# Will this change to a Trainium2 kernel pass its check?

The kernel runs 4 model parts in a row (deberta, fastc, griffin, zamba) on the 8 cores of one Trainium2 chip. It is written with Tile and Bass and kept as a source tree under src/, which a build step joins into one file. The check builds it, runs it in the instruction-level simulator with the race detector on, and compares the outputs with a reference. The source before the change passes.

## The change

~~~diff
--- a/src/common/export.py
+++ b/src/common/export.py
@@ -3,8 +3,8 @@
 def rows(k, index, n, f):
     buf = k.nc.dram_tensor(f"root_out{index}", [CORES * n, f], BF)[:, :]
     return Part(buf, lambda r: buf[r * n : (r + 1) * n, :])
-def columns(k, index, a, f):
-    buf = k.nc.dram_tensor(f"root_out{index}", [a * 128, CORES * f], BF)[:, :]
+def columns(k, index, a, f, part=0):
+    buf = k.nc.dram_tensor(f"root_out{index}_{part}", [a * 128, CORES * f], BF)[:, :]
     parts = buf.rearrange("(a p) f -> p a f", p=128)
     return Part(buf, lambda r: parts[:, :, r * f : (r + 1) * f])
 def tile(k, name, f):
--- a/src/griffin/channels.py
+++ b/src/griffin/channels.py
@@ -6,12 +6,12 @@
         every = k.t[f"g_{key}{h}"] = k.sb(f"g_{key}all", [128, KR, HALF])
         names |= {f"{key}_main{h}": every[:, :8, :], f"{key}_extra{h}": every[:, 8:, :]}
     return names
-def expect(k, root, **more):
+def expect(k, **more):
     names = channel_tiles(k, "t")
     for h in range(2):
         k.t[f"g_hall{h}"], k.t[f"g_ss{h}"], k.t[f"g_got{h}"] = k.sb("g_hall", [128, KD, HALF]), k.sb("g_ss8", [8, HALF], F32), k.sb("g_got", [128, KD, HALF])
         names |= {f"hall{h}": k[f"g_hall{h}"][:], f"ss{h}": k[f"g_ss{h}"][:], f"got{h}": k[f"g_got{h}"][:]}
-    k.open(root, **names, **more)
+    k.open(**names, **more)
 def post_main(k, key, half, tile):
     k.window.post(f"{key}_main{half}", tile[:], repeat="R p t -> S p R t")
 def post_extra(k, key, half, tile):
--- a/src/griffin/inproj.py
+++ b/src/griffin/inproj.py
@@ -5,8 +5,8 @@
 from src.common.taps import convolve
 from src.griffin import channels
 from src.griffin.config import BLOCK, EPS, EXT, HALF, KB, MAIN, OWN, PAD, TOKENS
-def expect(k):
-    k.open(h=k.sb("g_h", [128, KB // 2, 2 * 768])[:], rs=k.sb("g_rs", [1, 768], F32)[:], **channels.channel_tiles(k, "u"))
+def expect(k, root):
+    k.open(root, h=k.sb("g_h", [128, KB // 2, 2 * 768])[:], rs=k.sb("g_rs", [1, 768], F32)[:], **channels.channel_tiles(k, "u"))
 def gather(k):
     nc, y1 = k.nc, k["y1"]
     y1T, sq, ss = k.sb("g_y1T", [128, KB // 2, OWN, 2]), k.sb("g_ysq", [OWN, BLOCK]), k.sb("ln_mv", [128, 2], F32)
--- a/src/griffin/mlp.py
+++ b/src/griffin/mlp.py
@@ -21,15 +21,19 @@
         k.nc.scalar.activation(out=gl[:], in_=t[:], func=AF.Gelu_apprx_tanh)
     def unit(self, m):
         self.k.nc.vector.tensor_tensor(out=self.hid[:, m, :], in0=self.ps[m, 1][:], in1=self.gl[m][:], op=ALU.mult)
-    def rest(self, between):
+    def gated(self, first, second=lambda: None):
         self.product(0, 1)
         self.gate(0)
-        for m in (1, 2):
-            self.product(m, 0)
-            self.unit(m - 1)
-            self.product(m, 1)
-            self.gate(m)
-        between()
+        self.product(1, 0)
+        first()
+        self.unit(0)
+        self.product(1, 1)
+        self.gate(1)
+        self.product(2, 0)
+        self.unit(1)
+        self.product(2, 1)
+        self.gate(2)
+        second()
         self.unit(2)
     def down(self):
         k, w, hid, part = self.k, self.k.stream.get("g_down"), self.hid, self.k.sb("g_part", [128, KD, HALF])
@@ -43,10 +47,10 @@
     add_up(k, ps[:], k[f"g_got{half}"])
     k.nc.vector.tensor_tensor(out=y[:], in0=ps[:], in1=k[f"g_rb{half}"][:], op=ALU.mult)
     k.nc.vector.tensor_tensor(out=y2T[:, here], in0=y[:], in1=k["g_x1"][:, here], op=ALU.add)
-def rows(k):
-    ps, out = k.ps(5, [128, 4, 128], BF), k.sb("g_rows", [128, 4, 128])
-    for a in range(4):
-        k.nc.tensor.transpose(ps[:, a, :], k["y2T"][:, a * 128 : (a + 1) * 128], k["ident"][:])
+def rows(k, half):
+    ps, out = k.ps(5, [128, 2, 128], BF), k.sb("g_rows", [128, 2, 128])
+    for a in range(2):
+        k.nc.tensor.transpose(ps[:, a, :], k["y2T"][:, half * HALF + a * 128 : half * HALF + (a + 1) * 128], k["ident"][:])
     k.nc.vector.tensor_copy(out=out[:], in_=ps[:])
     return out
 
--- a/src/griffin/plan.py
+++ b/src/griffin/plan.py
@@ -18,7 +18,7 @@
         s("g_x1", 2 * ROW, "g.out", "z.out"), s("g_x1g", HROW, "g.out", "g.mlp", copies=2), s("g_hall", KD * HROW, "g.proj", "g.end", copies=2),
         s("g_ss8", 2 * HROW, "g.proj", "g.end", copies=2), s("g_got", KD * HROW, "g.proj", "z.ssd", copies=2),
         s("g_t", 2 * HROW, "g.mlp", "g.end", copies=2), s("g_gl", 2 * HROW, "g.mlp", "g.end", copies=2),
-        s("g_hid", MH * HROW, "g.mlp", "z.in", copies=2), s("g_part", KD * HROW, "g.down", "z.in", copies=2), s("g_y", 2 * HROW, "g.end", "z.ssd", copies=2), s("y2T", ROW, "g.end", "z.out"), s("g_rows", ROW, "z.ssd", "z.out"),
+        s("g_hid", MH * HROW, "g.mlp", "z.in", copies=2), s("g_part", KD * HROW, "g.down", "z.in", copies=2), s("g_y", 2 * HROW, "g.end", "z.ssd", copies=2), s("y2T", ROW, "g.end", "z.out"), s("g_rows", HROW, "z.proj", "z.out", copies=2),
     ]
     out += [s("g_" + n, 2 * HROW, "g.gate", "g.scan", copies=2) for n in ("thr", "thi", "keep", "q", "iu")] + [s("g_trail", 2 * HROW, "g.gate", "g.scan", copies=4)]
     out += Columns.spans("g_cols", 26, "d.out", "f.ffn1", "g.end")
--- a/src/griffin/recurrent.py
+++ b/src/griffin/recurrent.py
@@ -37,12 +37,14 @@
     dve.tensor_scalar(out=iu[1][e], in0=thi[1], scalar1=1.0, scalar2=None, op0=ALU.add)
     dve.tensor_tensor(out=iu[1][e], in0=iu[1][e], in1=ucs[1][e], op=ALU.mult)
     dve.scalar_tensor_tensor(out=iu[0][:], in0=thi[0][:], scalar=1.0, in1=ucs[0][:], op0=ALU.add, op1=ALU.mult)
+    sends = []
     for i, (n, post) in enumerate(zip(part, (channels.post_main, channels.post_extra))):
         start = k["g_trails"][i][:n, HALF - 1 :] if half else 0.0
         dve.tensor_tensor(out=iu[i][:n], in0=iu[i][:n], in1=q[i][:n], op=ALU.mult)
         dve.tensor_tensor_scan(out=trail[i][:n], data0=keep[i][:n], data1=iu[i][:n], initial=start, op0=ALU.mult, op1=ALU.add)
         ts = k.sb("g_ts", [128, HALF])
         dve.tensor_tensor(out=ts[:n], in0=trail[i][:n], in1=sides[i][:n], op=ALU.mult)
-        post(k, "t", half, ts)
+        sends.append(lambda post=post, ts=ts: post(k, "t", half, ts))
     k.t["g_trails"] = trail
+    return sends
 
--- a/src/schedule.py
+++ b/src/schedule.py
@@ -71,7 +71,8 @@
     z_inputs.fold_weights(k)
     f_conv.run(k)
     k.stream.advance("f.ffn2")
-    g_inproj.expect(k)
+    k.t["y1_root"] = y1 = export.rows(k, 1, 96, 512)
+    g_inproj.expect(k, y1)
     f_ffn.second(k, lambda: g_inputs.fold_weights(k))
     f_tail.run(k)
 def griffin(k):
@@ -80,34 +81,38 @@
     k.idle(5)
     warm.keep(k, 4, 6)
     g_inproj.residual(k)
+    k.window.deliver(k["y1"][:])
+    export.store(k, 1, k["y1_root"])
     parts = [g_inproj.project(k, half) for half in range(2)]
     warm.keep(k, 7, 7)
-    y1 = export.rows(k, 1, 96, 512)
-    g_channels.expect(k, y1, **z_inproj.destinations(k))
+    g_channels.expect(k, **z_inproj.destinations(k))
     k.stream.advance("g.gate", k["g_u1"][0:1, 0, 0:16])
     k.table(AF.Exp)
     sums = [g_recurrent.gates(k, half, banks) for half, banks in enumerate(((0, 1, 2), (3, 6, 7)))]
-    for half in range(2):
-        g_recurrent.scan(k, half, sums[half], *parts[half])
+    sends = [g_recurrent.scan(k, half, sums[half], *parts[half]) for half in range(1)]
+    for send in sends[0]:
+        send()
+    sends.append(g_recurrent.scan(k, 1, sums[1], *parts[1]))
     k.table(rms.ROOT)
     warm.keep(k, 3, 12)
     g_output.send_squares(k, 0, g_output.project(k, 0, 10))
-    squares = g_output.project(k, 1, 4)
+    for send in sends[1]:
+        send()
     k.stream.advance("g.mlp", k["g_hall0"][0:1, 0, 0:16])
     k.t["g_hiddens"] = hiddens = [g_mlp.Hidden(k, half, banks) for banks in [Banks(k, [0, 1, 2, 3])] for half in range(2)]
     hiddens[0].product(0, 0)
     hiddens[0].norm()
-    g_output.send_squares(k, 1, squares)
-    k.window.deliver(k["y1"][:])
-    export.store(k, 1, y1)
-    hiddens[0].rest(lambda: hiddens[1].product(0, 0))
+    squares = []
+    hiddens[0].gated(lambda: squares.append(g_output.project(k, 1, 0)))
+    g_output.send_squares(k, 1, squares[0])
     k.table(rms.ROOT)
     hiddens[0].down()
     hiddens[1].norm()
 def zamba(k):
-    y2, y3 = export.columns(k, 2, 4, 128), [export.tile(k, "y3_all", 256) for _ in range(2)]
+    y2, y3 = [export.columns(k, 2, 2, 128, half) for half in range(2)], [export.tile(k, "y3_all", 256) for _ in range(2)]
     last = k["g_hiddens"][1]
-    last.rest(lambda: k.idle(2))
+    last.product(0, 0)
+    last.gated(lambda: None, lambda: k.idle(2))
     k.table(rms.ROOT)
     z_inproj.prepare(k)
     g_mlp.finish(k, 0)
@@ -120,8 +125,10 @@
             z_inproj.residual(k)
             k.stream.advance("z.proj", k["z_h"][0:1, 0, 0:16])
         if i == 3:
-            z_output.expect(k, y2, *y3)
+            z_output.expect(k, *y2, *y3)
             z_ssd.token_columns(k)
+            k.window.deliver(g_mlp.rows(k, 0)[:])
+            export.store(k, 2, y2[0])
     z_inproj.project(k, behind)
     z_ssd.scaled_values(k)
     z_ssd.products(k)
@@ -137,13 +144,13 @@
     z_output.project(k, 0, mixes[0][1])
     for t in range(2):
         z_output.send_squares(k, t, squares[t])
-    k.window.deliver(g_mlp.rows(k)[:])
-    export.store(k, 2, y2)
     k.table(rms.ROOT)
     z_output.project(k, 1, mixes[1][1])
+    k.window.deliver(g_mlp.rows(k, 1)[:], 1)
+    export.store(k, 2, y2[1], 256)
     z_output.residual_rows(k)
     for t in range(2):
-        k.window.deliver(z_output.finish(k, t)[:], 1 + t)
+        k.window.deliver(z_output.finish(k, t)[:], 2 + t)
         export.store(k, 3, y3[t], 128 * t)
     k.window.close()
 def run(tc, ins, outs):
~~~

## Review

The diff moves the export of y1 and of half 0 of y2 earlier and that of half 1 of y2 later, delays sends of t, and reorders griffin and zamba. Which files make up src/, so that the window, the plan and the export code can be located?

~~~text
$ wc -l src/*
     1 src/NAME
   206 src/build.py
    65 src/common/arena.py
    44 src/common/columns.py
    23 src/common/consts.py
    24 src/common/counts.py
    36 src/common/exchange.py
    15 src/common/export.py
    29 src/common/fold.py
    35 src/common/kit.py
    30 src/common/matmul.py
    42 src/common/mlp.py
    57 src/common/norms.py
    21 src/common/pipeline.py
    33 src/common/rms.py
   119 src/common/softmax.py
    53 src/common/stream.py
     8 src/common/taps.py
    34 src/common/vectors.py
    12 src/common/warm.py
    39 src/deberta/attention.py
    15 src/deberta/config.py
    51 src/deberta/inputs.py
    20 src/deberta/mlp.py
    21 src/deberta/output.py
    40 src/deberta/plan.py
    43 src/deberta/qkv.py
    31 src/fastc/attention.py
     9 src/fastc/config.py
    47 src/fastc/conv.py
    24 src/fastc/ffn.py
    56 src/fastc/inputs.py
     8 src/fastc/output.py
    58 src/fastc/plan.py
    60 src/fastc/qkv.py
     8 src/fastc/tail.py
    18 src/griffin/channels.py
    13 src/griffin/config.py
    63 src/griffin/inproj.py
    32 src/griffin/inputs.py
    51 src/griffin/mlp.py
    17 src/griffin/output.py
    58 src/griffin/plan.py
    47 src/griffin/recurrent.py
     9 src/main.py
   161 src/schedule.py
    13 src/zamba/config.py
    83 src/zamba/inproj.py
    48 src/zamba/inputs.py
    29 src/zamba/output.py
    40 src/zamba/plan.py
    69 src/zamba/ssd.py
  2168 total
~~~

The listing gave schedule.py 161 lines. In which order do griffin and zamba issue their posts, deliveries and stores before the change?

~~~text
$ cat -n src/schedule.py | sed -n '81,160p'
81	    warm.keep(k, 4, 6)
82	    g_inproj.residual(k)
83	    parts = [g_inproj.project(k, half) for half in range(2)]
84	    warm.keep(k, 7, 7)
85	    y1 = export.rows(k, 1, 96, 512)
86	    g_channels.expect(k, y1, **z_inproj.destinations(k))
87	    k.stream.advance("g.gate", k["g_u1"][0:1, 0, 0:16])
88	    k.table(AF.Exp)
89	    sums = [g_recurrent.gates(k, half, banks) for half, banks in enumerate(((0, 1, 2), (3, 6, 7)))]
90	    for half in range(2):
91	        g_recurrent.scan(k, half, sums[half], *parts[half])
92	    k.table(rms.ROOT)
93	    warm.keep(k, 3, 12)
94	    g_output.send_squares(k, 0, g_output.project(k, 0, 10))
95	    squares = g_output.project(k, 1, 4)
96	    k.stream.advance("g.mlp", k["g_hall0"][0:1, 0, 0:16])
97	    k.t["g_hiddens"] = hiddens = [g_mlp.Hidden(k, half, banks) for banks in [Banks(k, [0, 1, 2, 3])] for half in range(2)]
98	    hiddens[0].product(0, 0)
99	    hiddens[0].norm()
100	    g_output.send_squares(k, 1, squares)
101	    k.window.deliver(k["y1"][:])
102	    export.store(k, 1, y1)
103	    hiddens[0].rest(lambda: hiddens[1].product(0, 0))
104	    k.table(rms.ROOT)
105	    hiddens[0].down()
106	    hiddens[1].norm()
107	def zamba(k):
108	    y2, y3 = export.columns(k, 2, 4, 128), [export.tile(k, "y3_all", 256) for _ in range(2)]
109	    last = k["g_hiddens"][1]
110	    last.rest(lambda: k.idle(2))
111	    k.table(rms.ROOT)
112	    z_inproj.prepare(k)
113	    g_mlp.finish(k, 0)
114	    z_inproj.gather(k)
115	    last.down()
116	    k.idle(len(k.jobs))
117	    def behind(i):
118	        if i == 0:
119	            z_ssd.split_run(k)
120	            z_inproj.residual(k)
121	            k.stream.advance("z.proj", k["z_h"][0:1, 0, 0:16])
122	        if i == 3:
123	            z_output.expect(k, y2, *y3)
124	            z_ssd.token_columns(k)
125	    z_inproj.project(k, behind)
126	    z_ssd.scaled_values(k)
127	    z_ssd.products(k)
128	    z_ssd.spreads(k)
129	    z_ssd.fades(k)
130	    def link(h):
131	        if h < 2:
132	            z_ssd.links(k, *((0, 1), (1, 3))[h])
133	    z_inproj.gates(k, link)
134	    mixes = [z_ssd.mix(k, t) for t in range(2)]
135	    g_mlp.finish(k, 1)
136	    squares = [z_ssd.squares(k, t, ps) for t, (ps, _) in enumerate(mixes)]
137	    z_output.project(k, 0, mixes[0][1])
138	    for t in range(2):
139	        z_output.send_squares(k, t, squares[t])
140	    k.window.deliver(g_mlp.rows(k)[:])
141	    export.store(k, 2, y2)
142	    k.table(rms.ROOT)
143	    z_output.project(k, 1, mixes[1][1])
144	    z_output.residual_rows(k)
145	    for t in range(2):
146	        k.window.deliver(z_output.finish(k, t)[:], 1 + t)
147	        export.store(k, 3, y3[t], 128 * t)
148	    k.window.close()
149	def run(tc, ins, outs):
150	    k = Kit(tc, ins, outs)
151	    with ExitStack() as stack:
152	        spans = consts.spans(STAGES[0], STAGES[-1]) + warm.spans(STAGES[0], STAGES[-1]) + mlp.spans("d.mlp", "f.ffn2") + d_plan.spans() + f_plan.spans() + g_plan.spans() + z_plan.spans()
153	        loads = d_plan.loads(k.ins) + f_plan.loads(k.ins) + g_plan.loads(k) + z_plan.loads(k)
154	        k.arena = Arena(tc, stack, spans + [load.span() for load in loads], STAGES)
155	        k.stream, k.counts = Stream(k, loads, STAGES), CountSets(k)
156	        stack.enter_context(tc.manual_schedule())
157	        consts.build(k)
158	        load_inputs(k)
159	        fastc(k, deberta(k))
160	        griffin(k)
~~~

The listing gave exchange.py 36 lines. How are windows opened, posted to, delivered and closed there?

~~~text
$ cat -n src/common/exchange.py | sed -n '1,36p'
1	from concourse import mybir
2	from concourse.libnrt import PhysicalAddress, get_dma_mask_from_physical, logical_to_physical_core_id
3	CORES = 8
4	GROUPS = [list(range(CORES))]
5	ROOT_ENGINES = 4
6	def route_to_root(arm):
7	    rank = arm.logical % CORES
8	    root = logical_to_physical_core_id(arm.logical - rank, arm.node_id_4, trn_type="TRN2")
9	    free = get_dma_mask_from_physical(arm.pa.phys, root)
10	    usable = [e for e in range(16) if free >> e & 1]
11	    first = rank * ROOT_ENGINES
12	    mask = sum(1 << usable[(first + i) % len(usable)] for i in range(ROOT_ENGINES))
13	    return rank, PhysicalAddress.from_phys(root), mask
14	class Part:
15	    def __init__(self, buf, place, src=None):
16	        self.buf, self.place, self.src = buf, place, src
17	class Window:
18	    def __init__(self, kit, dsts, roots=()):
19	        self.kit, self.dsts, self.roots = kit, dsts, roots
20	        outs = [*dsts.values()] + [root.buf for root in roots]
21	        self.block = kit.tc.collective(replica_groups=GROUPS, shared_outs=outs, sems=len(outs))
22	        self.cc = self.block.__enter__()
23	        self.sems = dict(zip([*dsts, *range(len(roots))], self.cc.sems))
24	    def post(self, name, src, **pattern):
25	        cc, dst, sem = self.cc, self.dsts[name], self.sems[name]
26	        inc = cc.remote_dma_broadcast_einops(dst, src, remote_sem=sem, **pattern)
27	        cc.wait_inc(sem, inc, acquire=[dst])
28	    def deliver(self, src, i=0):
29	        cc, root, sem = self.cc, self.roots[i], self.sems[i]
30	        for arm in self.kit.tc.SwitchCoreId([mybir.EngineType.Pool]):
31	            rank, pa, mask = route_to_root(arm)
32	            cc.remote_dma(root.place(rank), src, remote_sem=sem, pid=pa.pnc, routing_id=pa.rid, dma_engine_mask=mask)
33	            if rank == 0:
34	                cc.wait_inc(sem, CORES * ROOT_ENGINES, acquire=[root.buf])
35	    def close(self):
36	        self.block.__exit__(None, None, None)
~~~

The exchange code gave each destination and each root its own semaphore from the block. How does arena.py place spans and copies?

~~~text
$ cat -n src/common/arena.py | sed -n '1,65p'
1	import random
2	from concourse import bass
3	SBUF_BYTES = 192 * 1024
4	BANK_BYTES = 2048
5	BANKS = 8
6	ALIGN = 32
7	TRIES = 400
8	class Span:
9	    def __init__(self, name, nbytes, first, last=None, copies=1):
10	        self.name, self.first, self.last, self.copies = name, first, last or first, copies
11	        self.nbytes = -(-nbytes // ALIGN) * ALIGN
12	def lay_out(spans, stages):
13	    at = {s: i for i, s in enumerate(stages)}
14	    named = {}
15	    for s in spans:
16	        one = named.setdefault(s.name, (s.nbytes, s.copies, []))
17	        assert one[:2] == (s.nbytes, s.copies) and at[s.first] <= at[s.last], s.name
18	        one[2].append((at[s.first], at[s.last]))
19	    def size(item):
20	        return item[1][0] * item[1][1]
21	    def life(item):
22	        return sum(b - a + 1 for a, b in item[1][2])
23	    seed = random.Random(1)
24	    for _ in range(TRIES):
25	        by_size, by_life, noise = seed.uniform(0.5, 2.5), seed.uniform(0, 3), seed.uniform(0, 1)
26	        order = sorted(named.items(), key=lambda x: -(size(x) ** by_size) * life(x) ** by_life * seed.uniform(1 - noise / 2, 1 + noise))
27	        plan, peak = place(order)
28	        if peak <= SBUF_BYTES:
29	            return plan
30	    use = [sum(size(item) for item in named.items() if any(a <= i <= b for a, b in item[1][2])) // 1024 for i in range(len(stages))]
31	    raise AssertionError(f"no plan fits: KB used by stage are {dict(zip(stages, use))}")
32	def place(items):
33	    placed, plan = [], {}
34	    for name, (nbytes, copies, lives) in items:
35	        size = nbytes * copies
36	        busy = sorted((o, o + n) for o, n, other in placed if any(x <= b and a <= y for a, b in lives for x, y in other))
37	        off = 0
38	        for lo, hi in busy:
39	            if off + size <= lo:
40	                break
41	            off = max(off, hi)
42	        placed.append((off, size, lives))
43	        plan[name] = (off, nbytes, copies)
44	    return plan, max(o + n for o, n, _ in placed)
45	class Arena:
46	    def __init__(self, tc, stack, spans, stages):
47	        self.plan = lay_out(spans, stages)
48	        self.turn = {}
49	        self.sbuf = stack.enter_context(tc.tile_pool(name="arena", bufs=1))
50	        self.psum = stack.enter_context(tc.tile_pool(name="banks", bufs=1, space=bass.MemoryType.PSUM))
51	    def sb(self, name, shape, dtype):
52	        off, nbytes, copies = self.plan[name]
53	        i = self.turn.get(name, 0)
54	        self.turn[name] = i + 1
55	        return self.sbuf.tile(shape, dtype, name=f"{name}_{i}", tag=f"{name}_{i}", offset=off + nbytes * (i % copies))
56	    def ps(self, bank, shape, dtype):
57	        i = self.turn["bank"] = self.turn.get("bank", 0) + 1
58	        return self.psum.tile(shape, dtype, name=f"ps{i}", tag=f"ps{i}", offset=bank * BANK_BYTES)
59	class Banks:
60	    def __init__(self, kit, banks, width=1):
61	        self.kit, self.banks, self.width, self.i = kit, banks, width, 0
62	    def take(self, shape, dtype):
63	        bank = self.banks[self.i % len(self.banks)]
64	        self.i += 1
65	        return self.kit.ps(bank, shape, dtype)
~~~

The diff moves g_output.project of half 1 into the MLP of half 0. Which PSUM banks and tiles does griffin/output.py use?

~~~text
$ cat -n src/griffin/output.py | sed -n '1,17p'
1	from src.common import rms, warm
2	from src.common.kit import ALU, F32
3	from src.common.matmul import accumulate
4	from src.griffin.config import HALF, KR, TOKENS
5	def project(k, half, dummies):
6	    every, nc, cols, w, here = k[f"g_t{half}"], k.nc, k["g_cols_"], k.stream.get("g_wo"), slice(half * HALF, (half + 1) * HALF)
7	    x1 = k["g_x1"] if half else k.sb("g_x1", [128, TOKENS], F32)
8	    ps = k.ps(6, [128, HALF], F32)
9	    accumulate(nc, ps[:], [(w[:, c, :], every[:, c, :]) for c in range(KR)])
10	    warm.keep(k, 4, dummies)
11	    x1g = k.sb("g_x1g", [128, HALF])
12	    nc.vector.scalar_tensor_tensor(out=x1[:, here], in0=ps[:], scalar=cols.at("b_o"), in1=k["g_x"][:, here], op0=ALU.add, op1=ALU.add)
13	    nc.vector.tensor_scalar(out=x1g[:], in0=x1[:, here], scalar1=cols.at("g_m"), scalar2=None, op0=ALU.mult)
14	    k.window.post(f"hall{half}", x1g[:], repeat="R p t -> S p R t")
15	    return rms.squares(k, "g", x1[:, here])
16	def send_squares(k, half, sq):
17	    k.window.post(f"ss{half}", rms.add_squares(k, "g", 7, sq)[:], repeat="R p t -> S (R p) t")
~~~

The diff places rows of half 0 on bank 5 inside the behind hook of z_inproj.project. Which PSUM banks hold live products there, and which engines run around hook 3?

~~~text
$ cat -n src/zamba/inproj.py | sed -n '1,80p'
1	from src.common import rms
2	from src.common.arena import Banks
3	from src.common.kit import AF, ALU, F32, ds
4	from src.common.matmul import accumulate
5	from src.common.taps import convolve
6	from src.zamba.config import BLOCK, CH, EPS, HEADS, KB, PAD, STATE, TILES, TOKENS
7	def destinations(k):
8	    return {"z_h": k.sb("z_h", [128, KB, TOKENS])[:], "z_ss": k.sb("z_ss8", [8, TOKENS], F32)[:]}
9	def gather(k):
10	    own = k["y2T"][:, :TOKENS]
11	    k.window.post("z_h", own, repeat="R p t -> S p R t")
12	    k.window.post("z_ss", rms.add_squares(k, "z", 7, rms.squares(k, "z", own, True))[:], repeat="R p t -> S (R p) t")
13	def residual(k):
14	    k.nc.gpsimd.tensor_copy(out=k.sb("z_x", [128, 2, TOKENS])[:], in_=k["z_h"][:, ds((k.rank("gpsimd") % 4) * 2, 2), :])
15	def product(k, bank, at, n):
16	    ps = bank.take([128, TOKENS], F32)
17	    accumulate(k.nc, ps[:n], [(k["z_wf"][:, f, at : at + n], k["z_h"][:, f, :]) for f in range(KB)])
18	    return ps
19	def prepare(k):
20	    k.nc.gpsimd.memset(k.sb("z_u", [128, TILES, TOKENS + PAD + 1])[:, :, :PAD], 0.0)
21	def project(k, between):
22	    nc, u, uc = k.nc, k["z_u"], k.sb("z_uc", [128, TILES, TOKENS])
23	    banks, conv, taken = k.t.setdefault("z_banks", Banks(k, [0, 1, 2, 3])), Banks(k, [4, 5]), {}
24	    small = product(k, banks, 2 * CH + 2 * STATE, HEADS)
25	    rb = rms.inverse(k, "z", 6, k["z_ss8"], BLOCK, EPS)
26	    sums = [product(k, banks, CH + i * 128, 128) for i in range(2)]
27	    dt = step_sizes(k, small, rb)
28	    k.table(AF.Exp)
29	    def leave(i):
30	        nc.vector.tensor_tensor(out=u[:, i, PAD : PAD + TOKENS], in0=sums[i][:], in1=rb[:], op=ALU.mult)
31	    def silu(i):
32	        ps, th = taken[i]
33	        nc.vector.scalar_tensor_tensor(out=uc[:, i, :], in0=th[:], scalar=1.0, in1=ps[:], op0=ALU.add, op1=ALU.mult)
34	    leave(0)
35	    for i in range(TILES):
36	        if i + 2 < TILES:
37	            sums.append(product(k, banks, CH + (i + 2) * 128, 128))
38	        if i + 1 < TILES:
39	            leave(i + 1)
40	        if i == 0:
41	            running_sums(k, dt)
42	        ps, th = taken[i] = conv.take([128, TOKENS], F32), k.sb("z_ct", [128, TOKENS], F32)
43	        convolve(k, ps[:], k["z_diag"][:, i], u[:, i], TOKENS)
44	        nc.scalar.activation(out=th[:], in_=ps[:], func=AF.Tanh)
45	        if i:
46	            silu(i - 1)
47	        between(i)
48	    silu(TILES - 1)
49	def gate(k, h):
50	    nc, gz, gzo = k.nc, k["z_gz"], k["z_gzo"]
51	    t, th = k.sb("z_t", [128, 2, 128], F32), k.sb("z_th", [128, 2, 128], F32)
52	    ps = product(k, k["z_banks"], h * 128, 128)
53	    nc.vector.scalar_tensor_tensor(out=t[:], in0=ps[:].rearrange("p (a t) -> p a t", a=2), scalar=0.5, in1=k["z_rb"][:].rearrange("p (a t) -> p a t", a=2), op0=ALU.mult, op1=ALU.mult)
54	    nc.scalar.activation(out=th[:], in_=t[:], func=AF.Tanh)
55	    def rest():
56	        nc.vector.scalar_tensor_tensor(out=gz[:, :, h, :], in0=th[:], scalar=1.0, in1=t[:], op0=ALU.add, op1=ALU.mult)
57	        gain = k["z_cols_"].at("g_o", h)
58	        if h % 2:
59	            nc.scalar.activation(out=gzo[:, :, h, :], in_=gz[:, :, h, :], func=AF.Copy, scale=gain)
60	        else:
61	            nc.gpsimd.tensor_scalar(out=gzo[:, :, h, :], in0=gz[:, :, h, :], scalar1=gain, scalar2=1.0, op0=ALU.mult, op1=ALU.mult)
62	    return rest
63	def gates(k, between):
64	    k.sb("z_gz", [128, 2, HEADS, 128], F32)
65	    k.sb("z_gzo", [128, 2, HEADS, 128], F32)
66	    rest = None
67	    for h in range(HEADS):
68	        after = gate(k, h)
69	        if rest:
70	            rest()
71	        between(h)
72	        rest = after
73	    rest()
74	def step_sizes(k, ps, rb):
75	    dt, da = (k.sb("z_dt", [HEADS, TOKENS], F32) for _ in range(2))
76	    k.nc.vector.tensor_tensor(out=da[:], in0=ps[:HEADS], in1=rb[:HEADS], op=ALU.mult)
77	    k.nc.scalar.activation(out=dt[:], in_=da[:], func=AF.Softplus, bias=k["z_cols_"].at("dt_bias"), scale=1.0)
78	    return dt
79	def running_sums(k, dt):
80	    da, run = (k.sb("z_dt", [HEADS, TOKENS], F32) for _ in range(2))
~~~

arena.py line 58 gives each PSUM tile a fixed bank offset, and zamba/inproj.py lines 23 and 42 give conv banks 4 and 5 in turn; no line read tells how Tile handles overlap. Hazards named: bank 5 of taken[3] against rows of half 0; g_tall, g_x and g_wo read after stage g.mlp. What do the docs say of releases and slots?

~~~text
$ grep -rnE '[Rr]elease|deadlock|offset=' docs
(library or docs, not printed)
~~~

The search in docs/ pointed to lines 48 to 65 of programming-models/02-tile.md for tile offsets and line 246 for releases that depend on all accessors. What happens to an earlier tile used after a later tile takes its bytes?

~~~text
$ cat -n docs/trainium-docs/programming-models/02-tile.md | sed -n '46,68p'
(library or docs, not printed)
~~~

zamba/inproj.py line 35 loops over TILES, which line 6 imports from zamba/config.py. What are TILES, HEADS and the other sizes there, so that the count of loop rounds after hook 3 is known?

~~~text
$ cat -n src/zamba/config.py | sed -n '1,13p'
1	TOKENS, D, BLOCK, INNER, STATE = 256, 2048, 1024, 4096, 128
2	HEADS, HD = 4, 128
3	CH = HEADS * HD
4	KB = BLOCK // 128
5	TILES = HEADS + 2
6	COLS = 2 * CH + 2 * STATE + HEADS
7	FT = D // 128
8	TAPS, PAD = 4, 3
9	EPS = 1e-5
10	STAGES = ["z.in", "z.proj", "z.conv", "z.ssd", "z.out", "z.end"]
11	ALL = ("core_a", "core_b", "hbm")
12	SPEC = {"zamba_w_z": (None, ALL), "zamba_w_dt": (None, ALL), "zamba_w_o": (ALL, None)}
13	SPEC |= {f"zamba_{v}": (ALL,) for v in ("dt_bias", "a_log", "skip", "g_o")}
~~~

zamba/config.py line 2 gives HEADS 4, so TILES is 6: rounds 0 to 3 take banks 4, 5, 4, 5, and silu(3) reads bank 5 in round 4, after hook 3. By 02-tile.md line 48, on tiles placed with offset=, a tile's first write waits for the last use of the tiles written before it on its bytes. Does manual_schedule keep the written order of each engine?

~~~text
$ grep -rnE manual_schedule docs/trainium-docs/programming-models/02-tile.md
(library or docs, not printed)
~~~

g_output.project of half 1 reads g_tall, g_x and g_wo and would now follow the g.mlp advance. Which spans and loads in src/ begin at g.mlp and so could lie on those bytes?

~~~text
$ grep -rnE '"g\.(out|mlp|down)"' src
src/griffin/config.py:10:STAGES = ["g.in", "g.proj", "g.gate", "g.scan", "g.out", "g.mlp", "g.down", "g.end"]
src/griffin/plan.py:13:        s("g_h", KB * 768 * 2, "f.ffn2", "g.proj"), s("g_x", ROW, "g.proj", "g.out"), s("g_cb", 8, "f.ffn1", "g.proj"), s("g_bt", 4, "f.ffn1"),
src/griffin/plan.py:17:        s("g_uall", KR * HROW, "f.ffn2", "g.gate", copies=2), s("g_ts", HROW, "g.scan", "g.out", copies=4), s("g_tall", KR * HROW, "g.proj", "g.out", copies=2),
src/griffin/plan.py:18:        s("g_x1", 2 * ROW, "g.out", "z.out"), s("g_x1g", HROW, "g.out", "g.mlp", copies=2), s("g_hall", KD * HROW, "g.proj", "g.end", copies=2),
src/griffin/plan.py:20:        s("g_t", 2 * HROW, "g.mlp", "g.end", copies=2), s("g_gl", 2 * HROW, "g.mlp", "g.end", copies=2),
src/griffin/plan.py:21:        s("g_hid", MH * HROW, "g.mlp", "z.in", copies=2), s("g_part", KD * HROW, "g.down", "z.in", copies=2), s("g_y", 2 * HROW, "g.end", "z.ssd", copies=2), s("y2T", ROW, "g.end", "z.out"), s("g_rows", ROW, "z.ssd", "z.out"),
src/griffin/plan.py:25:    return out + rms.spans("g", HALF, "g.out", "z.ssd", 2)
src/griffin/plan.py:55:        whole("g_wo", [128, KR, 128], tiles("w_o"), "f.out", "g.out"), whole("g_gate", [128, KD, HID], tiles("w_mgate"), "f.ffn2", "g.end"),
src/griffin/plan.py:57:        whole("g_down", [128, MH, D], tiles("w_mdown"), "g.mlp", "z.in"),
src/schedule.py:96:    k.stream.advance("g.mlp", k["g_hall0"][0:1, 0, 0:16])
src/zamba/plan.py:37:        Load("z_z", [128, 2 * KB, CH], [((every,) * 3, z)], "g.mlp", "z.ssd"),
~~~

02-tile.md line 184 says that without an engine list each engine issues in written order, and the region opens at schedule.py line 156. The stage search showed g_t, g_gl, g_hid, g_down and z_z starting at g.mlp, beyond the end of g_tall, g_x and g_wo. Does the cycle on bank 5 stop the changed kernel?

## Verdict

1. The change moves the rows of half 0 from after z_output.project into hook 3 of z_inproj.project, still on PSUM bank 5.
2. Before, silu(TILES - 1) had ended the convolutions ahead of that allocation.
3. TILES is 6 (zamba/config.py 2, 5) and conv alternates banks 4 and 5 (zamba/inproj.py 23, 42), so taken[3] is on bank 5. Hook 3 (line 47) runs before silu(3), which round 4 issues on nc.vector (lines 33, 46).
4. The transposes of rows write bank 5, so they wait for the last use of taken[3], silu(3) (02-tile.md line 48). The vector copy of rows waits for the transposes and stands ahead of silu(3). Manual order (schedule.py 156; 02-tile.md 184) forbids a swap: vector copy, transposes and silu(3) form a cycle.
5. Second risk, open: half 1 of g_output.project reads g_tall, g_x and g_wo, whose spans end at g.out, after g_down, z_z, g_hid, g_t and g_gl begin at g.mlp (griffin/plan.py 13, 17, 20, 21, 55, 57; zamba/plan.py 37). Offsets were not computed; some overlaps could give a similar cycle.
6. Closed: roots 0 to 3 match deliver indices (exchange.py 23, 29). Open: window closing and Pool waits, and whether the new g_rows span fits.
7. Step 4 weighs most and fires: deadlock.

Forecast: deadlock.

## The check

~~~text
tile_stack_deberta_fastc_griffin_zamba.py: 50 modules, 2026 lines
E   concourse.bass_interp.DeadlockException: Deadlock detected!
E   Tile ps199_4415 (needed by I-4417, InstMatmult from src/griffin/mlp.py:53) is waiting for a slot of tag 'ps199' (without tag= or offset=, a tile's tag is its name) of pool 'banks' (bufs=1); live tiles on the bytes of that tag's free slots: ps197_4393.
E   If tiles on the same bytes must be live at the same time, give one of them other bytes, for example with offset= or a larger ring window.
Core 0 deadlocked waiting for tile slot ps199_4415 (space=PSUM, bytes=262144, tag=Some("ps199_banks_100")) in I-4417
(cores stuck: [0]; every core's waits and its program are in check.log)
1 failed
~~~

## Finding the cause

The cycle on bank 5 did stop the build: ps199, written by the transpose at src/griffin/mlp.py line 53, waits for ps197. The lines of running_sums past zamba/inproj.py line 80 are unread. Do they take bank 6 or 7, which rows of half 0 could use?

~~~text
$ cat -n src/zamba/inproj.py | sed -n '74,83p'
74	def step_sizes(k, ps, rb):
75	    dt, da = (k.sb("z_dt", [HEADS, TOKENS], F32) for _ in range(2))
76	    k.nc.vector.tensor_tensor(out=da[:], in0=ps[:HEADS], in1=rb[:HEADS], op=ALU.mult)
77	    k.nc.scalar.activation(out=dt[:], in_=da[:], func=AF.Softplus, bias=k["z_cols_"].at("dt_bias"), scale=1.0)
78	    return dt
79	def running_sums(k, dt):
80	    da, run = (k.sb("z_dt", [HEADS, TOKENS], F32) for _ in range(2))
81	    k.nc.vector.tensor_scalar(out=da[:], in0=dt[:], scalar1=k["z_negA"][:], scalar2=None, op0=ALU.mult)
82	    k.nc.vector.tensor_tensor_scan(out=run[:], data0=k["z_one"][:], data1=da[:], initial=0.0, op0=ALU.mult, op1=ALU.add)
83	    k.t["z_dts"] = (dt, run)
~~~

The message points to line 53 of the changed griffin/mlp.py, and no listing of that file has been printed so far. Which exact line of the changed file allocates the bank in rows?

~~~text
$ cat -n src/griffin/mlp.py | sed -n '40,55p'
40	        products = [Product([(w[:, m, f * 128 : (f + 1) * 128], hid[:, m, :]) for m in range(MH)], part[:, f, :]) for f in range(KD)]
41	        pipeline.run(k, f"g_down{self.half}", products, (4, 5, 6, 7), [w, hid, part], HALF)
42	        k.window.post(f"got{self.half}", part[:], rearrange="R p S t -> S p R t")
43	def finish(k, half):
44	    here = slice(half * HALF, (half + 1) * HALF)
45	    y2T = k["y2T"] if half else k.sb("y2T", [128, TOKENS])
46	    ps, y = k.ps(3 + half, [128, HALF], F32), k.sb("g_y", [128, HALF], F32)
47	    add_up(k, ps[:], k[f"g_got{half}"])
48	    k.nc.vector.tensor_tensor(out=y[:], in0=ps[:], in1=k[f"g_rb{half}"][:], op=ALU.mult)
49	    k.nc.vector.tensor_tensor(out=y2T[:, here], in0=y[:], in1=k["g_x1"][:, here], op=ALU.add)
50	def rows(k, half):
51	    ps, out = k.ps(5, [128, 2, 128], BF), k.sb("g_rows", [128, 2, 128])
52	    for a in range(2):
53	        k.nc.tensor.transpose(ps[:, a, :], k["y2T"][:, half * HALF + a * 128 : half * HALF + (a + 1) * 128], k["ident"][:])
54	    k.nc.vector.tensor_copy(out=out[:], in_=ps[:])
55	    return out
~~~

The message names ps197_4393 as live in the slot that ps199_4415 needs. Which lines of check.log mention ps197, ps198 or ps199, with their waiting instructions?

~~~text
$ grep -rnE 'ps19[789]|g_tall|w_g_wo|g_x_|zamba/inproj.py:3[0-9]' check.log
74:Core 0, ins I-4998, InstTensorTensor from src/zamba/inproj.py:30 deadlocked waiting for instruction I-4419, InstTensorCopy from src/griffin/mlp.py:54 to start in instruction I-4998
80:Core 0, ins I-5006, InstTensorScalarPtr from src/zamba/inproj.py:33 deadlocked waiting for instruction I-4998, InstTensorTensor from src/zamba/inproj.py:30 to start in instruction I-5006
81:Core 0, ins I-5009, InstMatmult from src/common/taps.py:8 deadlocked waiting for instruction I-4998, InstTensorTensor from src/zamba/inproj.py:30 to complete in instruction I-5009
84:Core 0, ins I-5010, InstMatmult from src/common/taps.py:8 deadlocked waiting for instruction I-4998, InstTensorTensor from src/zamba/inproj.py:30 to complete in instruction I-5010
86:Core 0, ins I-5011, InstMatmult from src/common/taps.py:8 deadlocked waiting for instruction I-4998, InstTensorTensor from src/zamba/inproj.py:30 to complete in instruction I-5011
88:Core 0, ins I-5012, InstMatmult from src/common/taps.py:8 deadlocked waiting for instruction I-4998, InstTensorTensor from src/zamba/inproj.py:30 to complete in instruction I-5012
92:Core 0, ins I-5014, InstTensorScalarPtr from src/zamba/inproj.py:33 deadlocked waiting for instruction I-5005, InstActivation from src/zamba/inproj.py:44 to complete in instruction I-5014
93:Core 0, ins I-5014, InstTensorScalarPtr from src/zamba/inproj.py:33 deadlocked waiting for instruction I-5006, InstTensorScalarPtr from src/zamba/inproj.py:33 to start in instruction I-5014
94:Core 0, ins I-5015, InstTensorScalarPtr from src/zamba/inproj.py:33 deadlocked waiting for instruction I-5013, InstActivation from src/zamba/inproj.py:44 to complete in instruction I-5015
95:Core 0, ins I-5015, InstTensorScalarPtr from src/zamba/inproj.py:33 deadlocked waiting for instruction I-5014, InstTensorScalarPtr from src/zamba/inproj.py:33 to start in instruction I-5015
100:Core 0, ins I-5021, InstMatmult from src/zamba/ssd.py:37 deadlocked waiting for instruction I-5006, InstTensorScalarPtr from src/zamba/inproj.py:33 to complete in instruction I-5021
108:Core 0, ins I-5022, InstTensorScalarPtr from src/zamba/ssd.py:39 deadlocked waiting for instruction I-5015, InstTensorScalarPtr from src/zamba/inproj.py:33 to start in instruction I-5022
125:Core 0, ins I-5030, InstMatmult from src/zamba/ssd.py:37 deadlocked waiting for instruction I-5006, InstTensorScalarPtr from src/zamba/inproj.py:33 to complete in instruction I-5030
146:Core 0, ins I-5037, InstMatmult from src/zamba/ssd.py:44 deadlocked waiting for instruction I-5014, InstTensorScalarPtr from src/zamba/inproj.py:33 to complete in instruction I-5037
147:Core 0, ins I-5037, InstMatmult from src/zamba/ssd.py:44 deadlocked waiting for instruction I-5015, InstTensorScalarPtr from src/zamba/inproj.py:33 to complete in instruction I-5037
149:Core 0, ins I-5038, InstMatmult from src/zamba/ssd.py:44 deadlocked waiting for instruction I-5014, InstTensorScalarPtr from src/zamba/inproj.py:33 to complete in instruction I-5038
[cut]
~~~

Does pipeline.run issue the copies out of its banks before it returns, so that bank 5 is free for half 1?

~~~text
$ cat -n src/common/pipeline.py | sed -n '1,21p'
1	from src.common.kit import F32
2	class Product:
3	    def __init__(self, pairs, out):
4	        self.pairs, self.out = pairs, out
5	def run(k, name, products, banks, tiles, n):
6	    nc, counts = k.nc, k.counts.take()
7	    ps = [k.ps(bank, [128, n], F32) for bank in banks]
8	    left, done = [], {}
9	    with k.tc.tile_critical(name=name, done=done):
10	        for i, p in enumerate(products):
11	            slot, engine = ps[i % len(ps)], ("dve", "act")[i % 2]
12	            if i >= len(ps):
13	                counts.wait("pe", left[i - len(ps)])
14	            last = len(p.pairs) - 1
15	            for j, (lhsT, rhs) in enumerate(p.pairs):
16	                inst = nc.tensor.matmul(slot[:], lhsT=lhsT, rhs=rhs, start=j == 0, stop=j == last)
17	            counts.wait(engine, counts.tick("pe", inst))
18	            src = slot[:] if len(p.out.shape) == 2 else slot[:].rearrange("p (a b) -> p a b", a=p.out.shape[1])
19	            inst = nc.scalar.copy(out=p.out, in_=src) if engine == "act" else nc.vector.tensor_copy(out=p.out, in_=src)
20	            left.append(counts.tick(engine, inst))
21	        done.update(counts.done([*tiles, *ps]))
~~~

pipeline.py lines 9 to 21 issue the copies out of bank 5 before run returns, and zamba/inproj.py lines 79 to 83 take no bank. check.log line 74 shows nc.vector stuck behind the copy at mlp.py line 54. Does bank 6 for the rows of half 0 cure the cycle?

The message says that ps199, written by the transpose at griffin/mlp.py line 53, waits for the bytes of ps197. The change calls g_mlp.rows(k, 0) in hook 3 of z_inproj.project and leaves it on bank 5. There conv alternates banks 4 and 5 (zamba/inproj.py lines 23 and 42), so round 3 holds bank 5, and silu(3), its last reader (line 33), is issued on nc.vector in round 4. The copy of rows (mlp.py line 54) stands before it on nc.vector; check.log line 74 shows the next vector instruction waiting for that copy to start. The copy needs the transposes, the transposes need silu(3), and silu(3) stands behind the copy. Bank 6 was read last by the activation in rms.inverse, issued before the loop.

~~~diff
--- a/src/griffin/mlp.py
+++ b/src/griffin/mlp.py
@@ -48,7 +48,7 @@
     k.nc.vector.tensor_tensor(out=y[:], in0=ps[:], in1=k[f"g_rb{half}"][:], op=ALU.mult)
     k.nc.vector.tensor_tensor(out=y2T[:, here], in0=y[:], in1=k["g_x1"][:, here], op=ALU.add)
 def rows(k, half):
-    ps, out = k.ps(5, [128, 2, 128], BF), k.sb("g_rows", [128, 2, 128])
+    ps, out = k.ps(6 - half, [128, 2, 128], BF), k.sb("g_rows", [128, 2, 128])
     for a in range(2):
         k.nc.tensor.transpose(ps[:, a, :], k["y2T"][:, half * HALF + a * 128 : half * HALF + (a + 1) * 128], k["ident"][:])
     k.nc.vector.tensor_copy(out=out[:], in_=ps[:])
~~~

The build likely gets past the slot of the row tile, because bank 6 has no later reader of its earlier tile at hook 3, and half 1 keeps bank 5. The check likely passes; a doubt remains on the bytes of g_tall, g_x and g_wo after stage g.mlp.

~~~text
tile_stack_deberta_fastc_griffin_zamba.py: 50 modules, 2026 lines
Relative error of output 0 in the simulator: 3.490e-03
Relative error of output 1 in the simulator: 4.746e-03
Relative error of output 2 in the simulator: 7.045e-03
Relative error of output 3 in the simulator: 8.129e-03
1 passed
~~~

## Why

In src/zamba/inproj.py, round 3 of project puts its convolution on PSUM bank 5, and silu(3), which reads it, is issued on nc.vector in round 4. The change calls rows for half 0 in hook 3, between the two, also on bank 5. Its transposes wait for silu(3), its vector copy waits for the transposes, and silu(3) stands behind that copy. Tile's scheduler stopped the build, naming ps199 and live tile ps197; check.log line 74 shows the next vector instruction waiting for the copy to start. With k.ps(6 - half) as the one edit, the check passed.

In these runs, the build failed when rows in hook 3 took the bank of a convolution whose silu came later on nc.vector, and the check passed when rows came after those silus or, in hook 3, took bank 6.

Read before the verdict: src/schedule.py:81-160, src/common/exchange.py:1-36, src/common/arena.py:1-65, src/griffin/output.py:1-17, src/zamba/inproj.py:1-80, docs/trainium-docs/programming-models/02-tile.md:46-68, src/zamba/config.py:1-13.
